# Will this change to a Trainium2 kernel pass its check?

The kernel runs 3 model parts in a row (vith, minicpm2, bitnet) on the 8 cores of one Trainium2 chip. It is written with Tile and Bass and kept as a source tree under src/, which a build step joins into one file. The check builds it, runs it in the instruction-level simulator with the race detector on, and compares the outputs with a reference. The source before the change passes.

## The change

~~~diff
--- a/src/common/exchange.py
+++ b/src/common/exchange.py
@@ -100,8 +100,6 @@
         start += n
         entry = rehearsal.sends[start - 1][1]
     return [k for k, _, _ in rehearsal.sends]
-def to_owners(out, src):
-    return Move(out, src, rearrange="R (S i) c f -> S (c i) R f")
 def partial(out, src):
     return Move(out, src, rearrange="R (S i) f -> S (R i) f")
 def rows_in_dram(out, src):
--- a/src/common/own.py
+++ b/src/common/own.py
@@ -1,21 +1,8 @@
 from src.common.env import BF16, F32, P
 from src.common.groups import OWN
-from src.common.weave import COLUMN, Pause, pe
+from src.common.weave import pe
 def block(ap, b, width):
     return ap[:, b * width : (b + 1) * width]
-def project_own(env, ring, own_t, w, kn, half, width):
-    out = []
-    for b in range(half // width):
-        ps = env.arena.bank(ring, [P, width])
-        for k in range(kn):
-            for g in range(2):
-                c0 = g * half + b * width
-                env.nc.tensor.matmul(ps[64 * g : 64 * g + 64, :], lhsT=own_t[:, k, :], rhs=w[:, k, c0 : c0 + width], start=k == 0, stop=k == kn - 1)
-            if k % 4 == 3:
-                yield pe(width, 4)
-        out.append(ps)
-        yield Pause(cost=(kn % 4) * width * COLUMN)
-    return out
 def sum_own(env, ring, parts, group, half, width):
     out = []
     for b in range(half // width):
@@ -39,9 +26,4 @@
     return column.unsqueeze(len(shape) - 1).to_broadcast(shape)
 def folds(column):
     return column.rearrange("p (g b) -> p g b", g=2)
-def turn_mix(env, ring, got, kd):
-    ps = env.arena.bank(ring, [P, kd, 64], BF16)
-    for k in range(kd):
-        env.nc.tensor.transpose(ps[:, k, :], got[:, k * P : (k + 1) * P], env.consts.ident[0:64, 0:64])
-    return ps
 
--- /dev/null
+++ b/src/common/partials.py
@@ -0,0 +1,15 @@
+from src.common.env import P
+from src.common.exchange import partial
+from src.common.mm import accumulate, over
+def project(env, name, group, ring, port, side, w, kn, width, block=512):
+    parts = []
+    for c in range(group.n):
+        part = env.arena.tile(f"{name}_part{group.name}", [P, width], slots=group.n)
+        for n0 in range(0, width, block):
+            n1 = min(n0 + block, width)
+            ps = env.arena.bank(ring, [P, n1 - n0])
+            yield from accumulate(env, ps[:], over(kn, lambda j: side(j, c), lambda j: w(j, n0, n1)), n1 - n0)
+            env.copy(part[:, n0:n1], ps[:])
+        parts.append(part)
+    port.send([partial(g[:], p[:]) for g, p in zip(port.tiles, parts)])
+
--- a/src/common/stream.py
+++ b/src/common/stream.py
@@ -1,6 +1,6 @@
 from src.common.env import BF16
 RING = 12
-RATE = 0.24e6
+RATE = 0.2e6
 LATENCY = 2.0
 BYTES = 2
 def columns(tile, src, parts):
--- a/src/minicpm2/attn.py
+++ b/src/minicpm2/attn.py
@@ -1,7 +1,7 @@
 from src.common.attend import attend
-from src.common.env import P
-from src.common.own import turn_mix
-from src.minicpm2.config import DH, KD, MY_Q
+from src.common.env import BF16, P
+from src.common.weave import Pause
+from src.minicpm2.config import DH, MY_Q
 PLACES = ((0, 0), (0, 64), (1, 0))
 def mix_of(env, group, rings, qkv):
     nc = env.nc
@@ -18,9 +18,14 @@
             units.append((scores, m + 1, lambda c: v[:, c, :], lambda i=i, h=h: mix[:, i, h * DH : (h + 1) * DH]))
     yield from attend(env, f"m{group.name}", rings, units, DH)
     return mix
-def own_mix(env, ring, got):
-    ps = turn_mix(env, ring, got[:].rearrange("p r f -> p (r f)"), KD)
-    mixT = env.arena.tile("m_mixT", [P, KD, 64], slots=2)
-    env.copy(mixT[:], ps[:])
+def turn_mix(env, group, rings, mix):
+    mixT = env.arena.tile(f"m_mixT{group.name}", [P, 2, group.width])
+    env.nc.vector.memset(mixT[64:128, 1, :], 0.0)
+    for j, n in enumerate((P, DH)):
+        ps = env.arena.bank(rings["t"], [n, group.width], BF16)
+        for c in range(group.n):
+            env.nc.tensor.transpose(ps[:, c * P : (c + 1) * P], mix[:, c, j * P : j * P + n], env.consts.ident[:])
+        env.copy(mixT[0:n, j, :], ps[:])
+    yield Pause(cost=0.1 + 0.1 * group.n, wait=0.5)
     return mixT
 
--- a/src/minicpm2/chain.py
+++ b/src/minicpm2/chain.py
@@ -1,8 +1,9 @@
-from src.common.exchange import Landing, to_owners
+from src.common.exchange import Landing
+from src.common.partials import project
 from src.common.weave import need, wait
 from src.minicpm2 import attn, entry, ffn, oproj, qkv
-from src.minicpm2.config import D, DH, KD, MY_Q
-LAG = {"input": {"A": 8.0, "B": 11.0}, "mix": {"0": 4.5, "1": 8.0}, "gather": {"0": 6.0, "1": 12.0}, "sum": {"0": 7.0, "1": 12.0}}
+from src.minicpm2.config import D, KD, KH
+LAG = {"input": {"A": 8.0, "B": 11.0}, "gather": {"0": 6.0, "1": 12.0}, "sum": {"0": 7.0, "1": 12.0}}
 def inputs(env, s, source, rings):
     y0, own = s.y0[source.name], 16 * source.n
     port = env.ports.open(f"m_in{source.name}", [Landing(f"m_hT{source.name}", [128, 8, KD * own])])
@@ -14,19 +15,21 @@
     env.done(f"qkv{source.name}")
 def rest(env, s, g, rings):
     t, own = s.tiles, 16 * g.n
-    port = env.ports.open(f"m_mix{g.name}", [Landing(f"m_gotmix{g.name}", [64, 8, MY_Q * DH], zero=True, view=lambda ap: ap[g.own, :, :])])
-    mix = yield from attn.mix_of(env, g, rings, s.mqkv)
-    port.send([to_owners(port.tile[g.own, :, :], mix[:])])
-    yield wait(LAG["mix"][g.name])
+    mixT = yield from attn.turn_mix(env, g, rings, (yield from attn.mix_of(env, g, rings, s.mqkv)))
+    yield need("m_wo")
+    got = env.ports.open(f"m_o{g.name}", [Landing(f"m_goto{g.name}{c}", [128, D]) for c in range(g.n)])
+    wo = t["m_wo"]
+    yield from project(env, "m_o", g, rings["mm"], got, lambda j, c: mixT[:, j, c * 128 : (c + 1) * 128], lambda j, n0, n1: wo[:, j, n0:n1], 2, D)
+    yield wait(LAG["sum"][g.name])
     ah = env.ports.open(f"m_h{g.name}", [Landing(f"m_h2T{g.name}", [128, 8, KD * own])])
-    yield need("m_wo")
-    x1 = yield from oproj.project_and_norm(env, g, rings, ah, attn.own_mix(env, rings["t"], port.tile), t["m_wo"], s.mx[int(g.name)], s.cols["m"]["g_m"])
+    x1 = yield from oproj.sum_and_norm(env, g, rings, ah, got.tiles, s.mx[int(g.name)], s.cols["m"]["g_m"])
     env.done(f"m_o{g.name}")
     yield wait(LAG["gather"][g.name])
     yield need("m_wup")
     hid = yield from ffn.hidden(env, g, rings["mm"], ah.tile, t["m_wgate"], t["m_wup"])
     got = env.ports.open(f"m_part{g.name}", [Landing(f"m_got{g.name}{c}", [128, D]) for c in range(g.n)])
-    yield from ffn.down(env, g, rings["mm"], got, hid, t["m_wdown"])
+    wd = t["m_wdown"]
+    yield from project(env, "m_d", g, rings["mm"], got, lambda j, c: hid[:, j, c * 128 : (c + 1) * 128], lambda j, n0, n1: wd[:, j, n0:n1], KH, D)
     env.done(f"m_part{g.name}")
     yield wait(LAG["sum"][g.name])
     s.y1[g.name] = yield from ffn.finish(env, g, rings["mm"], got.tiles, x1)
--- a/src/minicpm2/config.py
+++ b/src/minicpm2/config.py
@@ -11,6 +11,6 @@
 EIGHT = ("core_a", "core_b", "hbm")
 SHARDS = {
     "minicpm2_w_q": (None, EIGHT), "minicpm2_w_k": (None, EIGHT), "minicpm2_w_v": (None, EIGHT),
-    "minicpm2_w_gate": (None, EIGHT), "minicpm2_w_up": (None, EIGHT), "minicpm2_w_down": (EIGHT, None),
+    "minicpm2_w_o": (EIGHT, None), "minicpm2_w_gate": (None, EIGHT), "minicpm2_w_up": (None, EIGHT), "minicpm2_w_down": (EIGHT, None),
 }
 
--- a/src/minicpm2/ffn.py
+++ b/src/minicpm2/ffn.py
@@ -1,8 +1,7 @@
 from src.common.env import ACT, ALU, F32, P
-from src.common.exchange import partial
 from src.common.mm import accumulate, over
 from src.common.own import block, sum_own
-from src.minicpm2.config import BLOCK, D, DEPTH, HALF, HM, KD, KH
+from src.minicpm2.config import BLOCK, DEPTH, HALF, HM, KD, KH
 def hidden(env, group, ring, hT, wgate, wup):
     nc, tile, n = env.nc, env.arena.tile, group.width
     env.act_table("silu")
@@ -19,16 +18,6 @@
         yield from accumulate(env, up[:], over(KD, lambda k: wup[:, k, cols], lambda k: four[:, :, k, :]), n)
         nc.vector.tensor_tensor(group.in_order(hid[:, j, :]), group.gathered(act[:]), group.gathered(up[:]), ALU.mult)
     return hid
-def down(env, group, ring, port, hid, wdown):
-    nc, parts = env.nc, []
-    for c in range(group.n):
-        part = env.arena.tile(f"m_part{group.name}", [P, D], slots=group.n)
-        for n0 in range(0, D, 512):
-            ps = env.arena.bank(ring, [P, 512])
-            yield from accumulate(env, ps[:], over(KH, lambda j: hid[:, j, c * P : (c + 1) * P], lambda j: wdown[:, j, n0 : n0 + 512]), 512)
-            env.copy(part[:, n0 : n0 + 512], ps[:])
-        parts.append(part)
-    port.send([partial(g[:], p[:]) for g, p in zip(port.tiles, parts)])
 def finish(env, group, ring, gots, x1):
     y = env.arena.tile(f"m_y{group.name}", [P, HALF])
     for b, ps in enumerate((yield from sum_own(env, ring, gots, group, HALF, BLOCK))):
--- a/src/minicpm2/loads.py
+++ b/src/minicpm2/loads.py
@@ -6,10 +6,11 @@
     s.add("m_wqkv", [P, KD, 384], lambda t: [
         (t[:, :, c0:c1], ins[f"minicpm2_w_{n}"].rearrange("(k p) n -> p k n", p=P))
         for n, c0, c1 in (("q", 0, 192), ("k", 192, 256), ("k", 256, 320), ("v", 320, 384))])
-    s.add("m_wo", [P, KD, D], lambda t: columns(t, ins["minicpm2_w_o"].rearrange("(k p) n -> p k n", p=P), 12))
+    wo = ins["minicpm2_w_o"]
+    s.add("m_wo", [P, 2, D], lambda t: columns(t[:, 0, :], wo[0:128, :], 3) + columns(t[0:64, 1, :], wo[128:192, :], 3))
     for n in ("gate", "up"):
-        s.add(f"m_w{n}", [P, KD, MY_HID], lambda t, n=n: columns(t, ins[f"minicpm2_w_{n}"].rearrange("(k p) n -> p k n", p=P), 4))
-    s.add("m_wdown", [HM, KH, D], lambda t: columns(t, ins["minicpm2_w_down"].rearrange("(k p) n -> p k n", p=HM), 12))
+        s.add(f"m_w{n}", [P, KD, MY_HID], lambda t, n=n: columns(t, ins[f"minicpm2_w_{n}"].rearrange("(k p) n -> p k n", p=P), 2))
+    s.add("m_wdown", [HM, KH, D], lambda t: columns(t, ins["minicpm2_w_down"].rearrange("(k p) n -> p k n", p=HM), 6))
 def vectors(env, vecs):
     return dict(g_a=vecs.add(env.ins["minicpm2_g_a"][:]), g_m=vecs.add(env.ins["minicpm2_g_m"][:]))
 
--- a/src/minicpm2/oproj.py
+++ b/src/minicpm2/oproj.py
@@ -1,14 +1,14 @@
 from src.common.env import ALU, F32, P
 from src.common.norms import combine, inv_sqrt, square_sum
-from src.common.own import block, folds, project_own, turn_own, turned, wide
+from src.common.own import block, folds, sum_own, turn_own, turned, wide
 from src.common.weave import wait
 from src.minicpm2.config import BLOCK, D, DEPTH, HALF, KD
-def project_and_norm(env, group, rings, port, mixT, wo, x, gain):
+def sum_and_norm(env, group, rings, port, gots, x, gain):
     nc, tile = env.nc, env.arena.tile
     own = 16 * group.n
     x1, h, junk = tile(f"m_r{group.name}", [P, HALF], F32), tile("m_h2", [P, HALF], slots=2), tile("m_junk", [P, HALF], slots=2)
     stats = []
-    for b, ps in enumerate((yield from project_own(env, rings["mm"], mixT, wo, KD, HALF, BLOCK))):
+    for b, ps in enumerate((yield from sum_own(env, rings["mm"], gots, group, HALF, BLOCK))):
         st, xb = env.arena.small(), block(x1, b, BLOCK)
         nc.vector.scalar_tensor_tensor(xb, ps[:], DEPTH, block(x, b, BLOCK), ALU.mult, ALU.add)
         square_sum(env, xb, st[:], block(junk, b, BLOCK))
--- a/src/schedule.py
+++ b/src/schedule.py
@@ -30,7 +30,7 @@
     "warm": [0, 1],
 }
 X = {"mm": "x.mm", "s": "x.s", "t": "x.t"}
-SHOW = False
+SHOW = True
 SECTIONS = [4, 4, 4, 4, 4, 4]
 Y = {"mm": "y.mm", "s": "y.s", "t": "y.t"}
 def emit(tc, ins, outs):
@@ -65,7 +65,7 @@
     s.vecs[1].load()
     loads(env, s, ["v_rows", "v_wo"])
     table_inputs(env, s)
-    loads(env, s, ["v_wup", "v_wdown", "m_wqkv"])
+    loads(env, s, ["v_wup", "v_wdown"])
     env.ports = Ports(env, SECTIONS, env.arena.rehearsal)
     weave(env, [("loads", bulk(env, s)), ("a", express(env, s)), ("b", back(env, s)), ("out", outputs(env, s)), ("cache", cache(env, s))])
 def table_inputs(env, s):
@@ -79,17 +79,18 @@
     s.mqkv = m_qkv.homes(env)
     yield pe(128, 8)
 def bulk(env, s):
+    yield need("v_qkv")
+    loads(env, s, ["m_wqkv", "m_wo"])
+    env.nc.vector.memset(s.tiles["m_wo"][64:128, 1, :], 0.0)
     yield need("v_attnA")
-    loads(env, s, ["m_wo"])
-    yield need("v_oB")
-    loads(env, s, ["m_wgate", "m_wup", "m_wdown", "b_v"])
+    loads(env, s, ["m_wgate", "m_wup", "m_wdown"])
+    yield need("v_oA")
+    loads(env, s, ["b_v", "b_wqkv"])
     yield need("v_downB")
-    loads(env, s, ["b_wqkv", "b_wo"])
+    loads(env, s, ["b_wo", "b_wgate", "b_wup"])
     yield need("m_part0")
     s.qblk = b_attn.home(env)
     env.done("b_qblk")
-    yield need("m_o1")
-    loads(env, s, ["b_wgate", "b_wup"])
     yield need("b_attn")
     loads(env, s, ["b_wd"])
 def express(env, s):
--- a/src/vith/attn.py
+++ b/src/vith/attn.py
@@ -1,7 +1,7 @@
 from src.common.attend import attend
-from src.common.env import ALU, P
-from src.common.own import turn_mix, wide
-from src.vith.config import DH, KD, MY_HEADS
+from src.common.env import ACT, BF16, P
+from src.common.weave import Pause
+from src.vith.config import DH, MY_HEADS
 def mix_of(env, group, rings, qkv):
     qT, kT, v = qkv
     mix = env.arena.tile("v_mix", [P, group.n, MY_HEADS * DH], slots=2)
@@ -13,9 +13,13 @@
             units.append((scores, 4, lambda c, h=h: v[:, c, h * DH : (h + 1) * DH], lambda j=j, h=h: mix[:, j, h * DH : (h + 1) * DH]))
     yield from attend(env, f"v{group.name}", rings, units, DH)
     return mix
-def own_mix(env, ring, got, bv):
-    ps = turn_mix(env, ring, got[:].rearrange("p r f -> p (r f)"), KD)
-    mixT = env.arena.tile("v_mixT", [P, KD, 64], slots=2)
-    env.nc.vector.tensor_tensor(mixT[:], ps[:], wide(bv, [P, KD, 64]), ALU.add)
+def turn_mix(env, group, rings, mix, bv):
+    mixT = env.arena.tile(f"v_mixT{group.name}", [DH, MY_HEADS, group.width])
+    for h in range(MY_HEADS):
+        ps = env.arena.bank(rings["t"], [DH, group.width], BF16)
+        for c in range(group.n):
+            env.nc.tensor.transpose(ps[:, c * P : (c + 1) * P], mix[:, c, h * DH : (h + 1) * DH], env.consts.ident[:])
+        env.nc.scalar.activation(mixT[:, h, :], ps[:], ACT.Identity, bias=bv[0:DH, h : h + 1])
+    yield Pause(cost=0.3, wait=0.5)
     return mixT
 
--- a/src/vith/chain.py
+++ b/src/vith/chain.py
@@ -1,9 +1,10 @@
 from src.common.env import ALU, F32
-from src.common.exchange import Landing, to_owners
-from src.common.weave import Pause, wait
+from src.common.exchange import Landing
+from src.common.partials import project
+from src.common.weave import Pause, need, wait
 from src.vith import attn, ffn, ln_in, oproj, qkv
-from src.vith.config import D, DH, GROUPS, KD, MY_HEADS, SCALE
-LAG = {"mix": {"A": 5.0, "B": 8.0}, "gather": {"A": 8.0, "B": 10.0}, "sum": {"A": 9.0, "B": 11.0}}
+from src.vith.config import D, GROUPS, KD, KH, MY_HEADS, SCALE
+LAG = {"gather": {"A": 8.0, "B": 10.0}, "sum": {"A": 9.0, "B": 11.0}}
 def prologue(env, s):
     t, cols = s.tiles, s.cols["v"]
     out, hTs, hs = qkv.homes(env), [env.arena.tile("v_hT", [128, KD, g.width], slots=2) for g in GROUPS], []
@@ -28,19 +29,22 @@
     env.done("v_qkv")
 def chain(env, s, g, rings):
     t, cols, own = s.tiles, s.cols["v"], 16 * g.n
-    am = env.ports.open(f"v_mix{g.name}", [Landing(f"v_gotmix{g.name}", [64, 8, MY_HEADS * DH], zero=True, view=lambda ap: ap[g.own, :, :])])
     mix = yield from attn.mix_of(env, g, rings, s.vqkv)
-    am.send([to_owners(am.tile[g.own, :, :], mix[:])])
     env.done(f"v_attn{g.name}")
-    yield wait(LAG["mix"][g.name])
+    mixT = yield from attn.turn_mix(env, g, rings, mix, cols["bv"])
+    yield need("v_wo")
+    got = env.ports.open(f"v_o{g.name}", [Landing(f"v_goto{g.name}{c}", [128, D]) for c in range(g.n)])
+    wo = t["v_wo"]
+    yield from project(env, "v_o", g, rings["mm"], got, lambda h, c: mixT[:, h, c * 128 : (c + 1) * 128], lambda h, n0, n1: wo[:, h, n0:n1], MY_HEADS, D)
+    yield wait(LAG["sum"][g.name])
     ah = env.ports.open(f"v_h{g.name}", [Landing(f"v_h2T{g.name}", [128, 8, KD * own])])
-    mixT = attn.own_mix(env, rings["t"], am.tile, cols["bv"])
-    base2 = yield from oproj.project_and_norm(env, g, rings, ah, mixT, t["v_wo"], s.base, t["v_rows"][:, 1, :], cols)
+    base2 = yield from oproj.sum_and_norm(env, g, rings, ah, got.tiles, s.base, t["v_rows"][:, 1, :], cols)
     env.done(f"v_o{g.name}")
     yield wait(LAG["gather"][g.name])
     hid = yield from ffn.up(env, g, rings["mm"], ah.tile, t["v_wup"], cols["bup"])
     got = env.ports.open(f"v_part{g.name}", [Landing(f"v_got{g.name}{c}", [128, D]) for c in range(g.n)])
-    yield from ffn.down(env, g, rings["mm"], got, hid, t["v_wdown"])
+    wd = t["v_wdown"]
+    yield from project(env, "v_d", g, rings["mm"], got, lambda j, c: hid[:, j, c * 128 : (c + 1) * 128], lambda j, n0, n1: wd[:, j, n0:n1], KH, D)
     env.done(f"v_down{g.name}")
     yield wait(LAG["sum"][g.name])
     s.y0[g.name] = yield from ffn.finish(env, g, rings["mm"], got.tiles, base2)
--- a/src/vith/config.py
+++ b/src/vith/config.py
@@ -12,7 +12,7 @@
 SHARDS = {
     "vith_w_q": (None, EIGHT), "vith_b_q": (EIGHT,),
     "vith_w_k": (None, EIGHT), "vith_b_k": (EIGHT,),
-    "vith_w_v": (None, EIGHT),
+    "vith_w_v": (None, EIGHT), "vith_b_v": (EIGHT,), "vith_w_o": (EIGHT, None),
     "vith_w_up": (None, EIGHT), "vith_b_up": (EIGHT,),
     "vith_w_down": (EIGHT, None),
 }
--- a/src/vith/ffn.py
+++ b/src/vith/ffn.py
@@ -1,8 +1,7 @@
 from src.common.env import ACT, ALU, P
-from src.common.exchange import partial
 from src.common.mm import accumulate, over
 from src.common.own import block, sum_own
-from src.vith.config import BLOCK, D, HALF, KD, KH
+from src.vith.config import BLOCK, HALF, KD, KH
 def up(env, group, ring, hT, wup, bup):
     env.act_table("gelu")
     hid, own = env.arena.tile("v_hid", [P, KH, group.width], slots=2), 16 * group.n
@@ -13,16 +12,6 @@
         env.act_table("gelu")
         env.nc.scalar.activation(group.in_order(hid[:, j, :]), group.gathered(ps[:]), ACT.Gelu_apprx_tanh, bias=bup[:, j : j + 1])
     return hid
-def down(env, group, ring, port, hid, wdown):
-    nc, parts = env.nc, []
-    for c in range(group.n):
-        part = env.arena.tile("v_part", [P, D], slots=4)
-        for n0, n1 in ((0, 512), (512, 1024), (1024, 1280)):
-            ps = env.arena.bank(ring, [P, n1 - n0])
-            yield from accumulate(env, ps[:], over(KH, lambda j: hid[:, j, c * P : (c + 1) * P], lambda j: wdown[:, j, n0:n1]), n1 - n0)
-            env.copy(part[:, n0:n1], ps[:])
-        parts.append(part)
-    port.send([partial(g[:], p[:]) for g, p in zip(port.tiles, parts)])
 def finish(env, group, ring, gots, base):
     y = env.arena.tile("v_y0", [P, HALF], slots=2)
     for b, ps in enumerate((yield from sum_own(env, ring, gots, group, HALF, BLOCK))):
--- a/src/vith/loads.py
+++ b/src/vith/loads.py
@@ -1,16 +1,16 @@
 from concourse import bass
 from src.common.env import P
 from src.common.stream import columns
-from src.vith.config import D, DH, HALF, KD, KH
+from src.vith.config import D, DH, HALF, KD, KH, MY_HEADS
 def add(env):
     ins, s = env.ins, env.stream
     for m in range(4):
         s.add(f"v_x{m}", [P, D], lambda t, m=m: [(t[:], ins["vith_x"][m * P : (m + 1) * P, :])], item="v_x", slots=4)
     for n in ("q", "k", "v"):
         s.add(f"v_w{n}", [P, KD, 160], lambda t, n=n: [(t[:], ins[f"vith_w_{n}"].rearrange("(k p) n -> p k n", p=P))])
-    s.add("v_wo", [P, KD, D], lambda t: columns(t, ins["vith_w_o"].rearrange("(k p) n -> p k n", p=P), 10))
-    s.add("v_wup", [P, KD, 640], lambda t: columns(t, ins["vith_w_up"].rearrange("(k p) n -> p k n", p=P), 5))
-    s.add("v_wdown", [P, KH, D], lambda t: columns(t, ins["vith_w_down"].rearrange("(k p) n -> p k n", p=P), 10))
+    s.add("v_wo", [DH, MY_HEADS, D], lambda t: columns(t, ins["vith_w_o"].rearrange("(h p) n -> p h n", p=DH), 5))
+    s.add("v_wup", [P, KD, 640], lambda t: columns(t, ins["vith_w_up"].rearrange("(k p) n -> p k n", p=P), 2))
+    s.add("v_wdown", [P, KH, D], lambda t: columns(t, ins["vith_w_down"].rearrange("(k p) n -> p k n", p=P), 5))
     s.add("v_rows", [P, 2, HALF], lambda t: [
         (t[64 * g : 64 * g + 64, i, :], ins[f"vith_b_{n}"][g * HALF : (g + 1) * HALF].partition_broadcast(64))
         for i, n in enumerate(("o", "down")) for g in range(2)])
@@ -24,11 +24,10 @@
 def early_vectors(env, vecs):
     ins = env.ins
     g_a, b_a = vecs.add(ins["vith_g_a"][:]), vecs.add(ins["vith_b_a"][:])
-    bk, bq = vecs.add(ins["vith_b_k"][:], DH), vecs.add(ins["vith_b_q"][:], DH)
-    return dict(g_a=g_a, b_a=b_a, bq=bq, bk=bk)
+    bk, bq, bv = (vecs.add(ins[f"vith_b_{n}"][:], DH) for n in "kqv")
+    return dict(g_a=g_a, b_a=b_a, bq=bq, bk=bk, bv=bv)
 def vectors(env, vecs):
     ins = env.ins
     g_m, b_m = vecs.add(ins["vith_g_m"][:]), vecs.add(ins["vith_b_m"][:])
-    bv, bup = vecs.add(ins["vith_b_v"][:]), vecs.add(ins["vith_b_up"][:])
-    return dict(g_m=g_m, b_m=b_m, bv=bv, bup=bup)
+    return dict(g_m=g_m, b_m=b_m, bup=vecs.add(ins["vith_b_up"][:]))
 
--- a/src/vith/oproj.py
+++ b/src/vith/oproj.py
@@ -1,18 +1,18 @@
 from src.common.env import ALU, F32, P
 from src.common.norms import combine, ln_scale, square_sum
-from src.common.own import block, folds, project_own, turn_own, turned, wide
+from src.common.own import block, folds, sum_own, turn_own, turned, wide
 from src.common.weave import wait
 from src.vith.config import BLOCK, D, HALF, KD
 def residual(env, x_own, b_o):
     base = env.arena.tile("v_base", [P, HALF], F32)
     env.nc.vector.tensor_tensor(base[:], x_own[:], b_o, ALU.add)
     return base
-def project_and_norm(env, group, rings, port, mixT, wo, base, b_down, cols):
+def sum_and_norm(env, group, rings, port, gots, base, b_down, cols):
     nc, tile = env.nc, env.arena.tile
     own = 16 * group.n
     x1, h, junk = tile("v_x1", [P, HALF], F32, slots=2), tile("v_h2", [P, HALF], slots=2), tile("v_junk", [P, HALF], slots=2)
     stats = []
-    for b, ps in enumerate((yield from project_own(env, rings["mm"], mixT, wo, KD, HALF, BLOCK))):
+    for b, ps in enumerate((yield from sum_own(env, rings["mm"], gots, group, HALF, BLOCK))):
         st, xb = env.arena.small(2), block(x1, b, BLOCK)
         nc.vector.scalar_tensor_tensor(xb, ps[:], 1.0, block(base, b, BLOCK), ALU.mult, ALU.add, accum_out=st[:, 0:1])
         square_sum(env, xb, st[:, 1:2], block(junk, b, BLOCK))
~~~

## Review

The diff moves m_wqkv into bulk, gates it and m_wo, which bulk already loaded behind v_attnA, on v_qkv, and also changes gates for b_* loads. The hunks of src/schedule.py raise this: which weave tasks run, in what order, and where is m_wqkv loaded, so that a load could come after its reader?

~~~text
$ cat -n src/schedule.py | sed -n '1,80p'
1	from types import SimpleNamespace
2	from src.bitnet import attn as b_attn
3	from src.bitnet import cache as b_cache
4	from src.bitnet import chain as b_chain
5	from src.bitnet import entry as b_entry
6	from src.bitnet import loads as b_loads
7	from src.bitnet import rope as b_rope
8	from src.common.arena import Arena
9	from src.common.consts import Consts
10	from src.common.env import Env
11	from src.common.exchange import Ports, plan_sections
12	from src.common.output import gather_rows, store_rows
13	from src.common.rehearsal import Ghost, Rehearsal
14	from src.common.rope import swap_matrix, table, table_load
15	from src.common.stream import Stream
16	from src.common.vectors import Vectors
17	from src.common.weave import need, pe, weave
18	from src.minicpm2 import chain as m_chain
19	from src.minicpm2 import entry as m_entry
20	from src.minicpm2 import loads as m_loads
21	from src.minicpm2 import qkv as m_qkv
22	from src.minicpm2.config import G0, G1
23	from src.vith import chain as v_chain
24	from src.vith import loads as v_loads
25	from src.vith.config import A, B
26	from src.vith.config import HALF as V_HALF
27	BANKS = {
28	    "x.mm": [0, 1], "x.s": [2], "x.t": [3], "y.mm": [4, 5], "y.s": [6], "y.t": [7],
29	    "xy.mm": [0, 1, 4, 5], "xy.s": [2, 6], "xy.t": [3, 7], "z": [6],
30	    "warm": [0, 1],
31	}
32	X = {"mm": "x.mm", "s": "x.s", "t": "x.t"}
33	SHOW = False
34	SECTIONS = [4, 4, 4, 4, 4, 4]
35	Y = {"mm": "y.mm", "s": "y.s", "t": "y.t"}
36	def emit(tc, ins, outs):
37	    ghost, rehearsal = Ghost(), Rehearsal()
38	    program(Env(ghost, ghost, ins, outs, Arena(BANKS, rehearsal), 0))
39	    sends = plan_sections(rehearsal, SECTIONS)
40	    if SHOW:
41	        print("MODEL", [(k, round(t, 1)) for k, (t, _), _ in rehearsal.sends], {k: round(v, 1) for k, v in rehearsal.events.items()})
42	        print("IDLE", round(sum(i[1] for i in rehearsal.idle), 1), [(round(t, 1), round(d, 1), who) for t, d, who in rehearsal.idle if d > 1.5])
43	    with tc.sbuf_pool(name="arena", bufs=1) as sbuf, tc.psum_pool(name="banks", bufs=1) as psum:
44	        pid = tc.nc.gpsimd.partition_id()
45	        with tc.manual_schedule():
46	            program(Env(tc, tc.nc, ins, outs, Arena(BANKS, rehearsal, sbuf, psum, sends), pid))
47	def loads(env, s, names):
48	    for name in names:
49	        s.tiles[name] = env.stream.load(name)
50	def program(env):
51	    s = SimpleNamespace(tiles={}, y0={}, y1={})
52	    env.stream = Stream(env)
53	    v_loads.add(env)
54	    m_loads.add(env)
55	    b_loads.add(env)
56	    env.consts = Consts(env)
57	    s.vecs = (Vectors(env, "early", env.nc.scalar), Vectors(env, "late", env.nc.sync))
58	    s.cols = {"v": v_loads.early_vectors(env, s.vecs[0])}
59	    s.vecs[0].load()
60	    env.consts.more(env)
61	    loads(env, s, ["v_x0", "v_wk", "v_x1", "v_wq", "v_x2", "v_wv", "v_x3"])
62	    s.tiles["v_xown"] = v_loads.own_rows(env)
63	    s.cols["v"].update(v_loads.vectors(env, s.vecs[1]))
64	    s.cols.update(m=m_loads.vectors(env, s.vecs[1]), b=b_loads.vectors(env, s.vecs[1]))
65	    s.vecs[1].load()
66	    loads(env, s, ["v_rows", "v_wo"])
67	    table_inputs(env, s)
68	    loads(env, s, ["v_wup", "v_wdown", "m_wqkv"])
69	    env.ports = Ports(env, SECTIONS, env.arena.rehearsal)
70	    weave(env, [("loads", bulk(env, s)), ("a", express(env, s)), ("b", back(env, s)), ("out", outputs(env, s)), ("cache", cache(env, s))])
71	def table_inputs(env, s):
72	    s.nat = {n: table_load(env, env.ins[f"minicpm2_{n}"], 512, 32) for n in ("cos", "sin")}
73	    s.cs = b_rope.load(env)
74	def tables(env, s):
75	    s.vecs[1].turn()
76	    s.rope = (table(env, "x.t", "m_cos", s.nat["cos"], 512, 32), table(env, "x.t", "m_sin", s.nat["sin"], 512, 32), swap_matrix(env, "swap32", 32))
77	    s.rot = b_rope.rotation(env, s.cs)
78	    s.mx = m_entry.homes(env)
79	    s.mqkv = m_qkv.homes(env)
80	    yield pe(128, 8)
~~~

Lines 61-70 show v_wo issued before weave and m_wqkv now leaving line 68 for bulk; lines 74-80 turn vector set 1 inside a weave task. They do not show the readers of m_wqkv. Following bulk further in the same file: what do the bulk gates wait on, and does any task there call need for m_wqkv?

~~~text
$ cat -n src/schedule.py | sed -n '80,155p'
80	    yield pe(128, 8)
81	def bulk(env, s):
82	    yield need("v_attnA")
83	    loads(env, s, ["m_wo"])
84	    yield need("v_oB")
85	    loads(env, s, ["m_wgate", "m_wup", "m_wdown", "b_v"])
86	    yield need("v_downB")
87	    loads(env, s, ["b_wqkv", "b_wo"])
88	    yield need("m_part0")
89	    s.qblk = b_attn.home(env)
90	    env.done("b_qblk")
91	    yield need("m_o1")
92	    loads(env, s, ["b_wgate", "b_wup"])
93	    yield need("b_attn")
94	    loads(env, s, ["b_wd"])
95	def express(env, s):
96	    yield from v_chain.prologue(env, s)
97	    yield from v_chain.chain(env, s, A, X)
98	    yield from m_chain.inputs(env, s, A, X)
99	    yield from m_chain.rest(env, s, G0, X)
100	    yield from b_chain.chain(env, s, X)
101	def back(env, s):
102	    yield need("v_qkv")
103	    yield from v_chain.chain(env, s, B, Y)
104	    yield from m_chain.inputs(env, s, B, Y)
105	    yield need("qkvA")
106	    yield from m_chain.rest(env, s, G1, Y)
107	def outputs(env, s):
108	    yield need("v_attnA")
109	    yield from tables(env, s)
110	    for event, name, y, g, out, half, again in (
111	        ("b_in", "y10", s.y1, G0, env.outs[1], 768, 1024), ("b_new", "y0A", s.y0, A, env.outs[0], V_HALF, 0),
112	        ("y0B", "y0B", s.y0, B, env.outs[0], V_HALF, 0), ("y11", "y11", s.y1, G1, env.outs[1], 768, 0)):
113	        yield need(event)
114	        rows = yield from gather_rows(env, f"rows_{name}", y[g.name], g, half, again)
115	        if again:
116	            s.x2 = b_entry.residual(env, rows)
117	            env.done("x2")
118	        store_rows(env, rows, out, g, half)
119	def cache(env, s):
120	    yield need("v_oB")
121	    s.kT = b_cache.home(env)
122	    nat = [env.stream.load(f"b_kn{i}") for i in range(4)]
123	    for i in range(12):
124	        yield need(f"b_kn{i}")
125	        yield b_cache.turn(env, "z", s.kT, nat[i], i)
126	        if i < 8:
127	            nat.append(env.stream.load(f"b_kn{i + 4}"))
128	    env.done("b_kT")
~~~

Lines 81-94 show the gates of bulk before the change: v_attnA, v_oB, v_downB, m_part0, m_o1 and b_attn. By lines 107-109, set 1 of the vectors is turned after v_attnA. They do not show need("m_wqkv"). The diff moves bv, cut into rows of DH values, into the early vectors made at line 58. How does Vectors place, load and turn an added vector, and how many rows fit?

~~~text
$ cat -n src/common/vectors.py | sed -n '1,45p'
1	from src.common.env import BF16, F32, P
2	class Vectors:
3	    def __init__(self, env, name, queue):
4	        self.env, self.queue = env, queue
5	        self.rows = env.arena.tile(f"{name}_rows", [P, P])
6	        self.cols = env.arena.tile(f"{name}_cols", [P, P], F32)
7	        self.moves = []
8	        self.used = 0
9	    def add(self, vec, width=P):
10	        n = vec.shape[0] // width
11	        first, self.used = self.used, self.used + n
12	        assert self.used <= P
13	        self.moves.append((self.rows[first : first + n, 0:width], vec.rearrange("(k w) -> k w", w=width)))
14	        return self.cols[:, first : first + n]
15	    def add_at(self, row, col, vec):
16	        self.moves.append((self.rows[row : row + 1, col : col + vec.shape[0]], vec.rearrange("(k w) -> k w", k=1)))
17	    def load(self):
18	        self.env.nc.vector.memset(self.rows[:], 0.0)
19	        for out, src in self.moves:
20	            self.queue.dma_start(out=out, in_=src)
21	    def turn(self):
22	        env, nc = self.env, self.env.nc
23	        ps = env.arena.bank("x.t", [P, P], BF16)
24	        nc.tensor.transpose(ps[:], self.rows[:], env.consts.ident[:])
25	        nc.vector.tensor_copy(self.cols[:], ps[:])
~~~

The moved bv, read as cols["bv"] in the chain hunk, also depends on when its set is turned. In src/vith/chain.py: where does the prologue turn set 0, and which lines copy or index the columns afterwards?

~~~text
$ cat -n src/vith/chain.py | sed -n '1,50p'
1	from src.common.env import ALU, F32
2	from src.common.exchange import Landing, to_owners
3	from src.common.weave import Pause, wait
4	from src.vith import attn, ffn, ln_in, oproj, qkv
5	from src.vith.config import D, DH, GROUPS, KD, MY_HEADS, SCALE
6	LAG = {"mix": {"A": 5.0, "B": 8.0}, "gather": {"A": 8.0, "B": 10.0}, "sum": {"A": 9.0, "B": 11.0}}
7	def prologue(env, s):
8	    t, cols = s.tiles, s.cols["v"]
9	    out, hTs, hs = qkv.homes(env), [env.arena.tile("v_hT", [128, KD, g.width], slots=2) for g in GROUPS], []
10	    for m in range(2):
11	        hs.append(ln_in.norm(env, t[f"v_x{m}"]))
12	        if m == 0:
13	            s.vecs[0].turn()
14	            cols["bq_s"] = env.arena.tile("v_bqs", [128, MY_HEADS], F32)
15	            env.nc.vector.tensor_scalar(cols["bq_s"][:], cols["bq"], SCALE, None, ALU.mult)
16	    env.warm(6.0)
17	    ln_in.turn(env, hs[0:2], hTs[0], cols["g_a"], cols["b_a"])
18	    for m in range(2, 4):
19	        hs.append(ln_in.norm(env, t[f"v_x{m}"]))
20	    yield Pause(cost=12.0)
21	    yield from qkv.project_qk(env, GROUPS[0], hTs[0], t["v_wq"], t["v_wk"], cols, out)
22	    ln_in.turn(env, hs[2:4], hTs[1], cols["g_a"], cols["b_a"])
23	    yield from qkv.project_v(env, GROUPS[0], hTs[0], t["v_wv"], out)
24	    yield from qkv.project_qk(env, GROUPS[1], hTs[1], t["v_wq"], t["v_wk"], cols, out)
25	    yield from qkv.project_v(env, GROUPS[1], hTs[1], t["v_wv"], out)
26	    s.base = oproj.residual(env, t["v_xown"], t["v_rows"][:, 0, :])
27	    s.vqkv = out
28	    env.done("v_qkv")
29	def chain(env, s, g, rings):
30	    t, cols, own = s.tiles, s.cols["v"], 16 * g.n
31	    am = env.ports.open(f"v_mix{g.name}", [Landing(f"v_gotmix{g.name}", [64, 8, MY_HEADS * DH], zero=True, view=lambda ap: ap[g.own, :, :])])
32	    mix = yield from attn.mix_of(env, g, rings, s.vqkv)
33	    am.send([to_owners(am.tile[g.own, :, :], mix[:])])
34	    env.done(f"v_attn{g.name}")
35	    yield wait(LAG["mix"][g.name])
36	    ah = env.ports.open(f"v_h{g.name}", [Landing(f"v_h2T{g.name}", [128, 8, KD * own])])
37	    mixT = attn.own_mix(env, rings["t"], am.tile, cols["bv"])
38	    base2 = yield from oproj.project_and_norm(env, g, rings, ah, mixT, t["v_wo"], s.base, t["v_rows"][:, 1, :], cols)
39	    env.done(f"v_o{g.name}")
40	    yield wait(LAG["gather"][g.name])
41	    hid = yield from ffn.up(env, g, rings["mm"], ah.tile, t["v_wup"], cols["bup"])
42	    got = env.ports.open(f"v_part{g.name}", [Landing(f"v_got{g.name}{c}", [128, D]) for c in range(g.n)])
43	    yield from ffn.down(env, g, rings["mm"], got, hid, t["v_wdown"])
44	    env.done(f"v_down{g.name}")
45	    yield wait(LAG["sum"][g.name])
46	    s.y0[g.name] = yield from ffn.finish(env, g, rings["mm"], got.tiles, base2)
47	    env.done(f"y0{g.name}")
~~~

Vectors.load zeroes all rows and turn transposes the whole set before line 17 of the chain, so the early bv columns are set in prologue at line 13, ahead of chain. Hazards to follow: sections and receive counts when mix sends become part sends, landing bytes, SBUF space, PSUM banks, m_wo order. What does exchange.py do per send and landing?

~~~text
$ cat -n src/common/exchange.py | sed -n '1,80p'
1	from contextlib import ExitStack
2	from dataclasses import dataclass, field
3	from src.common.env import BF16, RANKS
4	from src.common.rehearsal import Ghost
5	GROUP = [list(range(RANKS))]
6	SETTLE = 14.0
7	@dataclass
8	class Landing:
9	    name: str
10	    shape: list
11	    dtype: object = BF16
12	    zero: bool = False
13	    dram: bool = False
14	    view: object = None
15	    def make(self, env):
16	        if self.dram:
17	            return env.nc.dram_tensor(self.name, self.shape, self.dtype, addr_space="Shared")
18	        tile = env.arena.tile(self.name, self.shape, self.dtype)
19	        if self.zero:
20	            env.nc.vector.memset(tile[:], 0.0)
21	        return tile
22	    def written(self, tile):
23	        whole = tile[tuple(slice(None) for _ in self.shape)]
24	        return self.view(whole) if self.view else whole
25	@dataclass
26	class Move:
27	    out: object
28	    src: object
29	    repeat: str = None
30	    rearrange: str = None
31	    sizes: dict = None
32	@dataclass
33	class Port:
34	    key: str
35	    landings: list
36	    ports: object = None
37	    tiles: list = field(default_factory=list)
38	    sem: object = None
39	    @property
40	    def tile(self):
41	        return self.tiles[0]
42	    def send(self, moves):
43	        self.ports.send(self, moves)
44	    def gather(self, src):
45	        out = self.landings[0].written(self.tile)
46	        self.send([Move(out, src, repeat="R p f -> S p R f")])
47	class Ports:
48	    def __init__(self, env, sizes, rehearsal=None):
49	        self.env, self.sizes, self.rehearsal = env, sizes, rehearsal
50	        self.known, self.sent, self.section, self.stack = {}, 0, -1, ExitStack()
51	        if rehearsal is None:
52	            self.order = env.arena.sends
53	            self.enter()
54	    def open(self, key, landings):
55	        if self.rehearsal:
56	            port = self.known[key] = Port(key, landings, self)
57	            port.first = self.rehearsal.now
58	            port.tiles = [l.make(self.env) for l in landings]
59	            port.notes = self.rehearsal.tiles[-sum(not l.dram for l in landings) :] if any(not l.dram for l in landings) else []
60	            self.rehearsal.landings[key] = landings
61	            return port
62	        return self.known.setdefault(key, Port(key, landings, self))
63	    def enter(self):
64	        self.section += 1
65	        start = sum(self.sizes[: self.section])
66	        keys = self.order[start : start + self.sizes[self.section]] if self.section < len(self.sizes) else []
67	        if not keys:
68	            return
69	        outs = []
70	        for key in keys:
71	            port = self.known.setdefault(key, Port(key, self.env.arena.landings[key], self))
72	            port.tiles = [l.make(self.env) for l in port.landings]
73	            outs += [l.written(t) for l, t in zip(port.landings, port.tiles)]
74	        self.cc = self.stack.enter_context(self.env.tc.collective(replica_groups=GROUP, shared_outs=outs, sems=len(keys), stream=f"s{self.section % 2}"))
75	        for key, sem in zip(keys, self.cc.sems):
76	            self.known[key].sem = sem
77	    def send(self, port, moves):
78	        self.sent += 1
79	        if self.rehearsal:
80	            self.rehearsal.sends.append((port.key, self.rehearsal.now, port.notes))
~~~

The ports and tiles in the diff all take their bytes from env.arena, with names and slots. src/common/arena.py is used in src/schedule.py lines 38 and 46: how is a tile placed, and what fails when bytes run out?

~~~text
$ cat -n src/common/arena.py | sed -n '1,80p'
1	from random import Random
2	from concourse import mybir
3	from src.common.env import BF16, F32
4	from src.common.rehearsal import Ghost
5	CAPACITY = 212800
6	ALIGN = 32
7	BANK = 2048
8	def size_of(note):
9	    n = mybir.dt.size(note["dtype"])
10	    for d in note["shape"][1:]:
11	        n *= d
12	    return -(-n // ALIGN) * ALIGN
13	def items_of(notes):
14	    items = {}
15	    for n in notes:
16	        key, size = (n["name"], n["slot"]), size_of(n)
17	        old = items.get(key, (0, n["first"], n["last"]))
18	        items[key] = (max(size, old[0]), min(n["first"], old[1]), max(n["last"], old[2]))
19	    return [(k, *v) for k, v in items.items()]
20	def place(notes, tries=400):
21	    items = items_of(notes)
22	    span = max(i[3] for i in items)[0]
23	    best = None
24	    for n in range(tries):
25	        rng = Random(n)
26	        life, noise = (n % 8) / 4, 0.0 if n < 8 else 0.6
27	        weight = lambda i: i[1] * (1 + life * (i[3][0] - i[2][0]) / span) * (1 + noise * rng.random())
28	        offsets, failed = place_in_order(sorted(items, key=lambda i: (-weight(i), i[0])))
29	        if not failed:
30	            return offsets
31	        best = failed if best is None or failed[1] < best[1] else best
32	    key, size, first, last = best
33	    raise AssertionError(f"arena: no room for {key} ({size} bytes, {first}..{last}): {crowd(items, first, last)}")
34	def place_in_order(items):
35	    done, offsets = [], {}
36	    for key, size, first, last in items:
37	        at = 0
38	        for start, end, f, l in sorted(done):
39	            if f <= last and first <= l and start < at + size and at < end:
40	                at = end
41	        if at + size > CAPACITY:
42	            return None, (key, size, first, last)
43	        done.append((at, at + size, first, last))
44	        offsets[key] = at
45	    return offsets, None
46	def crowd(items, first, last):
47	    moments = sorted({i[2] for i in items if first <= i[2] <= last} | {first})
48	    total, when = max((sum(i[1] for i in items if i[2] <= t <= i[3]), t) for t in moments)
49	    alive = sorted(((i[1], i[0][0]) for i in items if i[2] <= when <= i[3]), reverse=True)
50	    return f"{total} bytes at {when}: {alive[:24]}"
51	class Arena:
52	    def __init__(self, rings, rehearsal, sbuf=None, psum=None, sends=()):
53	        self.rings, self.sbuf, self.psum = rings, sbuf, psum
54	        self.rehearsal = None if sbuf else rehearsal
55	        self.offsets = place(rehearsal.tiles) if sbuf else None
56	        self.sends, self.landings = sends, rehearsal.landings
57	        self.turns = {}
58	    def tile(self, name, shape, dtype=BF16, slots=1):
59	        if self.rehearsal:
60	            return self.rehearsal.tile(name, shape, dtype, slots)
61	        turn = self.turns[name] = self.turns.get(name, -1) + 1
62	        return self.sbuf.tile(shape, dtype, name=name, tag=f"{name}_{turn}", offset=self.offsets[name, turn % slots])
63	    def small(self, width=1, dtype=F32):
64	        return self.tile("small", [128, width], dtype, slots=48)
65	    def bank(self, ring, shape, dtype=F32):
66	        if self.rehearsal:
67	            return Ghost(None, list(shape))
68	        turn = self.turns[ring] = self.turns.get(ring, -1) + 1
69	        bank = self.rings[ring][turn % len(self.rings[ring])]
70	        return self.psum.tile(shape, dtype, name=f"ps_{ring}", tag=f"ps_{ring}_{turn}", offset=bank * BANK)
~~~

Arena lines 20-49 place by rehearsal lifetime under 212800 bytes and assert on failure; exchange lines 63-76 make landing tiles when a section is entered, four sends each. They do not show the widening of a landing's life. How do the remaining lines of exchange.py close a section, order sends and widen lifetimes?

~~~text
$ cat -n src/common/exchange.py | sed -n '77,115p'
77	    def send(self, port, moves):
78	        self.sent += 1
79	        if self.rehearsal:
80	            self.rehearsal.sends.append((port.key, self.rehearsal.now, port.notes))
81	            for m in moves:
82	                m.out(m.src)
83	                m.src._touch(SETTLE)
84	            return
85	        assert self.order[self.sent - 1] == port.key, (self.order[self.sent - 1], port.key)
86	        total = 0
87	        for m in moves:
88	            total += self.cc.remote_dma_broadcast_einops(m.out, m.src, remote_sem=port.sem, repeat=m.repeat, rearrange=m.rearrange, sizes=m.sizes)
89	        self.cc.wait_inc(port.sem, total, acquire=[l.written(t) for l, t in zip(port.landings, port.tiles)])
90	        if self.sent == sum(self.sizes[: self.section + 1]):
91	            self.stack.close()
92	            self.enter()
93	def plan_sections(rehearsal, sizes):
94	    assert sum(sizes) == len(rehearsal.sends), f"{len(rehearsal.sends)} sends: {[k for k, _, _ in rehearsal.sends]}"
95	    start, entry = 0, (0.0, 0)
96	    for n in sizes:
97	        for _, _, notes in rehearsal.sends[start : start + n]:
98	            for note in notes:
99	                note["first"] = min(note["first"], entry)
100	        start += n
101	        entry = rehearsal.sends[start - 1][1]
102	    return [k for k, _, _ in rehearsal.sends]
103	def to_owners(out, src):
104	    return Move(out, src, rearrange="R (S i) c f -> S (c i) R f")
105	def partial(out, src):
106	    return Move(out, src, rearrange="R (S i) f -> S (R i) f")
107	def rows_in_dram(out, src):
108	    return Move(out, src, repeat="R (c i) f -> S c R i f", sizes={"i": 16})
~~~

The diff adds turned copies and partial tiles of the o projection, whose lives come from the rehearsal, and changes the events that bulk needs. src/common/weave.py and src/common/rehearsal.py are named by the imports of src/schedule.py. Which lines of src/common/rehearsal.py record a tile's life?

~~~text
$ grep -rnE . src/common/rehearsal.py
1:class Ghost:
2:    def __init__(self, touch=None, shape=None):
3:        self._touch, self.shape = touch, shape
4:    def _next(self, *args, **named):
5:        for one in (self, *args, *named.values()):
6:            if isinstance(one, Ghost) and one._touch:
7:                one._touch()
8:        return Ghost(self._touch, self.shape)
9:    def __getattr__(self, name):
10:        if name.startswith("__"):
11:            raise AttributeError(name)
12:        return Ghost(self._touch, self.shape)
13:    __call__ = __getitem__ = __add__ = __radd__ = _next
14:    def __enter__(self):
15:        return self
16:    def __exit__(self, *_):
17:        return False
18:    def __iter__(self):
19:        return iter((self,))
20:class Rehearsal:
21:    def __init__(self):
22:        self.time, self.position, self.tiles, self.turns = 0.0, 0, [], {}
23:        self.sends, self.landings, self.events, self.idle = [], {}, {}, []
24:    @property
25:    def now(self):
26:        return self.time, self.position
27:    def tile(self, name, shape, dtype, slots):
28:        self.position += 1
29:        self.turns[name] = turn = self.turns.get(name, -1) + 1
30:        note = {"name": name, "slot": turn % slots, "slots": slots, "shape": list(shape), "dtype": dtype, "first": self.now, "last": self.now}
31:        self.tiles.append(note)
32:        def touch(longer=0.0):
33:            self.position += 1
34:            note["last"] = max(note["last"], (self.time + longer, self.position))
35:        return Ghost(touch, list(shape))
~~~

The changed bulk hunk loads m_wqkv and memsets m_wo after its load is issued. src/common/stream.py is in the diff and holds load. Does load issue the transfer at once, on which queue, and when is the event that need waits for set?

~~~text
$ cat -n src/common/stream.py | sed -n '1,60p'
1	from src.common.env import BF16
2	RING = 12
3	RATE = 0.24e6
4	LATENCY = 2.0
5	BYTES = 2
6	def columns(tile, src, parts):
7	    n = src.shape[-1] // parts
8	    last = (slice(None),) * (len(src.shape) - 1)
9	    return [(tile[(*last, slice(i * n, (i + 1) * n))], src[(*last, slice(i * n, (i + 1) * n))]) for i in range(parts)]
10	class Stream:
11	    def __init__(self, env):
12	        self.env = env
13	        self.sems = [env.tc.alloc_semaphore(f"stream{i}") for i in range(RING)]
14	        self.turn = 0
15	        self.free = 0.0
16	        self.loads = {}
17	    def add(self, name, shape, pieces, item=None, slots=1):
18	        self.loads[name] = (item or name, shape, pieces, slots)
19	    def load(self, *names, queue=None):
20	        env = self.env
21	        engine = queue or env.nc.sync
22	        tiles = []
23	        for name in names:
24	            item, shape, pieces, slots = self.loads.pop(name)
25	            tile = env.arena.tile(item, shape, BF16, slots)
26	            sem = self.sems[self.turn % RING]
27	            self.turn += 1
28	            moves = pieces(tile)
29	            with env.tc.tile_critical(name=f"load_{name}", done={(sem, 16 * len(moves)): [tile[:]]}):
30	                for dst, src in moves:
31	                    engine.dma_start(out=dst, in_=src).then_inc(sem, 16)
32	            tiles.append(tile)
33	            size = BYTES
34	            for n in shape:
35	                size *= n
36	            self.free = max(self.free, env.now) + size / RATE
37	            env.done(name, self.free + LATENCY)
38	        return tiles if len(names) > 1 else tiles[0]
~~~

Lines 23-31 of stream.py rotate 12 semaphores and pass tile_critical a done count; exchange lines 85-92 take sends in model order; rehearsal lines 30-35 set lives, though need's code was not among those lines. Ring reuse moves with the load order, so which text in docs says what done does when a semaphore is used again or another writer follows?

~~~text
$ grep -rnE 'tile_critical|done=|manual_schedule|reuse|overlapping offset|offset=' docs
(library or docs, not printed)
~~~

The grep pointed to docs/trainium-docs/programming-models/02-tile.md lines 118-176 for critical sections, where line 147 lets several sections use one semaphore, and by line 48 the first write to a tile placed by offset waits for the last use of tiles written earlier on those bytes. What do lines 135-180 say orders a later section on the same semaphore when earlier loads on it may be unfinished?

~~~text
$ cat -n docs/trainium-docs/programming-models/02-tile.md | sed -n '135,180p'
(library or docs, not printed)
~~~

For sections with done=, lines 147 and 157 say that the values of a listed semaphore are counted from section entry and that the body's increment waits for the previous section's count, which settles the 12-semaphore ring of this core's own loads. The diff removes helpers and imports by name. Does any line in src outside the changed hunks still use project_own, turn_mix, to_owners or COLUMN, and who uses z, xy and x.t banks and m_wqkv?

~~~text
$ grep -rnE 'project_own|turn_mix|to_owners|COLUMN|common\.own|m_wqkv|"z"|"xy|"x\.t"|def sum_own|need\("|MY_Q|zero=True' src
src/minicpm2/chain.py:1:from src.common.exchange import Landing, to_owners
src/minicpm2/chain.py:4:from src.minicpm2.config import D, DH, KD, MY_Q
src/minicpm2/chain.py:12:    yield need("m_wqkv")
src/minicpm2/chain.py:13:    yield from qkv.project(env, source, rings, port.tile, s.tiles["m_wqkv"], s.rope, s.mqkv)
src/minicpm2/chain.py:17:    port = env.ports.open(f"m_mix{g.name}", [Landing(f"m_gotmix{g.name}", [64, 8, MY_Q * DH], zero=True, view=lambda ap: ap[g.own, :, :])])
src/minicpm2/chain.py:19:    port.send([to_owners(port.tile[g.own, :, :], mix[:])])
src/minicpm2/chain.py:22:    yield need("m_wo")
src/minicpm2/chain.py:26:    yield need("m_wup")
src/minicpm2/config.py:5:MY_Q = 3
src/minicpm2/attn.py:3:from src.common.own import turn_mix
src/minicpm2/attn.py:4:from src.minicpm2.config import DH, KD, MY_Q
src/minicpm2/attn.py:9:    mix = env.arena.tile(f"m_mix{group.name}", [P, group.n, MY_Q * DH])
src/minicpm2/attn.py:22:    ps = turn_mix(env, ring, got[:].rearrange("p r f -> p (r f)"), KD)
src/minicpm2/ffn.py:4:from src.common.own import block, sum_own
src/minicpm2/loads.py:6:    s.add("m_wqkv", [P, KD, 384], lambda t: [
src/minicpm2/entry.py:3:from src.common.own import folds, turn_own, turned, wide
src/minicpm2/oproj.py:3:from src.common.own import block, folds, project_own, turn_own, turned, wide
src/minicpm2/oproj.py:11:    for b, ps in enumerate((yield from project_own(env, rings["mm"], mixT, wo, KD, HALF, BLOCK))):
src/schedule.py:28:    "x.mm": [0, 1], "x.s": [2], "x.t": [3], "y.mm": [4, 5], "y.s": [6], "y.t": [7],
src/schedule.py:29:    "xy.mm": [0, 1, 4, 5], "xy.s": [2, 6], "xy.t": [3, 7], "z": [6],
src/schedule.py:32:X = {"mm": "x.mm", "s": "x.s", "t": "x.t"}
src/schedule.py:68:    loads(env, s, ["v_wup", "v_wdown", "m_wqkv"])
src/schedule.py:76:    s.rope = (table(env, "x.t", "m_cos", s.nat["cos"], 512, 32), table(env, "x.t", "m_sin", s.nat["sin"], 512, 32), swap_matrix(env, "swap32", 32))
src/schedule.py:82:    yield need("v_attnA")
src/schedule.py:84:    yield need("v_oB")
src/schedule.py:86:    yield need("v_downB")
src/schedule.py:88:    yield need("m_part0")
src/schedule.py:91:    yield need("m_o1")
src/schedule.py:93:    yield need("b_attn")
src/schedule.py:102:    yield need("v_qkv")
src/schedule.py:105:    yield need("qkvA")
src/schedule.py:108:    yield need("v_attnA")
src/schedule.py:120:    yield need("v_oB")
src/schedule.py:125:        yield b_cache.turn(env, "z", s.kT, nat[i], i)
src/common/weave.py:2:COLUMN = 0.52e-3
src/common/weave.py:14:    return Pause(cost=max(columns * COLUMN, FLOOR) * count, bulk=bulk)
src/common/vectors.py:23:        ps = env.arena.bank("x.t", [P, P], BF16)
src/common/env.py:9:COLUMN, WARM = 0.52e-3, 0.3
src/common/env.py:40:        for _ in range(int(idle * WARM / (512 * COLUMN))):
src/common/own.py:3:from src.common.weave import COLUMN, Pause, pe
(64 lines in all)
~~~

The capped grep showed 40 of 64 lines; none of those printed shows a removed helper used outside the files the diff edits, but it proves no complete list, and bank users stay partly open. Does the changed kernel build and match the reference?

## Verdict

1. The change projects each core's own heads with a row shard of w_o and exchanges partial sums instead of mixes; loads start at other gates.
2. Late vectors are turned in outputs after v_attnA (schedule.py 108-109, 75). The new turn_mix reads bv right at that event, but bv now sits in the early set, turned in prologue (vith/chain.py 13). g_m and bup are read after the sum wait; their order behind the turn is likely.
3. bv fills two rows of 80 in rows that load zeroes (vectors.py 18), so bv[0:DH, h] matches head h.
4. m_wo rows 64-127 of slice 1 and the same rows of mixT are zeroed. The memset follows the load in program order.
5. Stream semaphores rotate over 12 loads (stream.py 26), but with done= the values of a listed semaphore start at section entry, and the body's increments wait for the previous section's count (02-tile.md 147, 157).
6. The mix send becomes one o send per chain, so the total of 24 stays; landings start at section entry (exchange.py 93-102).
7. SBUF placement follows rehearsed lives (arena.py 20-45). The fit with earlier bitnet loads is open; the smaller wo tiles likely leave room.
8. Banks at yields (x.t, z, xy) were not fully read. They stay open, and are likely harmless because turn_mix yields after its copies.
9. The heaviest risk is step 2, and it comes out safe.

Forecast: passes.

## The check

~~~text
tile_stack_vith_minicpm2_bitnet.py: 45 modules, 1522 lines
Relative error of output 0 in the simulator: 3.750e-03
Relative error of output 1 in the simulator: 4.217e-03
Relative error of output 2 in the simulator: 7.161e-03
1 passed
~~~

## What the pass rests on

The check passed with errors of 3.750e-03, 4.217e-03 and 7.161e-03, so it builds and matches. The choice of the early set for bv is the candidate, since late vectors are turned in outputs. In src/common/weave.py: can another task run between env.done for v_attnA and turn_mix when no yield stands between them?

~~~text
$ cat -n src/common/weave.py | sed -n '1,75p'
1	from dataclasses import dataclass
2	COLUMN = 0.52e-3
3	FLOOR = 0.06
4	IDLE = 1.5
5	@dataclass
6	class Pause:
7	    cost: float = 0.0
8	    wait: float = 0.0
9	    need: str = None
10	    vec: float = 0.0
11	    heavy: bool = False
12	    bulk: bool = False
13	def pe(columns, count=1, bulk=False):
14	    return Pause(cost=max(columns * COLUMN, FLOOR) * count, bulk=bulk)
15	def wait(us):
16	    return Pause(wait=us)
17	def need(event):
18	    return Pause(need=event)
19	def weave(env, streams):
20	    now, vector = env.now, 0.0
21	    left = {n: [g, now, None, False, False] for n, g in streams}
22	    while left:
23	        starts = {}
24	        for n, one in left.items():
25	            if one[2] in env.events:
26	                one[1], one[2] = max(one[1], env.events[one[2]]), None
27	            if one[2] is None:
28	                starts[n] = max(one[1], vector) if one[3] else one[1]
29	        assert starts, f"streams wait for { {n: one[2] for n, one in left.items()} }"
30	        name = min((n for n in starts if starts[n] <= now), key=lambda n: left[n][4], default=None)
31	        if name is None:
32	            name = min(starts, key=starts.get)
33	            if env.arena.rehearsal:
34	                env.arena.rehearsal.idle.append((now, starts[name] - now, {n: round(starts[n] - now, 1) if n in starts else one[2] for n, one in left.items()}))
35	            if starts[name] - now > IDLE:
36	                env.warm(starts[name] - now)
37	            now = starts[name]
38	        env.tick(now)
39	        try:
40	            p = next(left[name][0])
41	        except StopIteration:
42	            del left[name]
43	            continue
44	        vector = max(vector, now) + p.vec
45	        now += p.cost
46	        left[name][1:] = [now + p.wait, p.need, p.heavy, p.bulk]
47	    return now
~~~

The order of turn_mix against the late turn also rests on the body of turn_mix in the changed src/vith/attn.py. Does any yield precede its read of bv, and which engine reads it?

~~~text
$ cat -n src/vith/attn.py | sed -n '1,26p'
1	from src.common.attend import attend
2	from src.common.env import ACT, BF16, P
3	from src.common.weave import Pause
4	from src.vith.config import DH, MY_HEADS
5	def mix_of(env, group, rings, qkv):
6	    qT, kT, v = qkv
7	    mix = env.arena.tile("v_mix", [P, group.n, MY_HEADS * DH], slots=2)
8	    units = []
9	    for j, m in enumerate(group.chunks):
10	        for h in range(MY_HEADS):
11	            def scores(ps, m=m, h=h):
12	                env.nc.tensor.matmul(ps[:], lhsT=qT[:, h, m * P : (m + 1) * P], rhs=kT[:, h, :], start=True, stop=True)
13	            units.append((scores, 4, lambda c, h=h: v[:, c, h * DH : (h + 1) * DH], lambda j=j, h=h: mix[:, j, h * DH : (h + 1) * DH]))
14	    yield from attend(env, f"v{group.name}", rings, units, DH)
15	    return mix
16	def turn_mix(env, group, rings, mix, bv):
17	    mixT = env.arena.tile(f"v_mixT{group.name}", [DH, MY_HEADS, group.width])
18	    for h in range(MY_HEADS):
19	        ps = env.arena.bank(rings["t"], [DH, group.width], BF16)
20	        for c in range(group.n):
21	            env.nc.tensor.transpose(ps[:, c * P : (c + 1) * P], mix[:, c, h * DH : (h + 1) * DH], env.consts.ident[:])
22	        env.nc.scalar.activation(mixT[:, h, :], ps[:], ACT.Identity, bias=bv[0:DH, h : h + 1])
23	    yield Pause(cost=0.3, wait=0.5)
24	    return mixT
~~~

The patch would move bv between the two vector functions of src/vith/loads.py. What are their exact lines now, and do they keep the width of DH for each vector?

~~~text
$ cat -n src/vith/loads.py | sed -n '20,34p'
20	        for c in range(4):
21	            p = 64 * g + 16 * c
22	            env.nc.gpsimd.dma_start(out=t[p : p + 16, :], in_=env.ins["vith_x"][bass.ds(env.pid * 16 + 128 * c, 16), g * HALF : (g + 1) * HALF])
23	    return t
24	def early_vectors(env, vecs):
25	    ins = env.ins
26	    g_a, b_a = vecs.add(ins["vith_g_a"][:]), vecs.add(ins["vith_b_a"][:])
27	    bk, bq, bv = (vecs.add(ins[f"vith_b_{n}"][:], DH) for n in "kqv")
28	    return dict(g_a=g_a, b_a=b_a, bq=bq, bk=bk, bv=bv)
29	def vectors(env, vecs):
30	    ins = env.ins
31	    g_m, b_m = vecs.add(ins["vith_g_m"][:]), vecs.add(ins["vith_b_m"][:])
32	    return dict(g_m=g_m, b_m=b_m, bup=vecs.add(ins["vith_b_up"][:]))
~~~

The lines answer that no other task can run there: weave.py line 40 resumes a task only at a yield, and turn_mix reads bv through nc.scalar.activation at line 22 before its yield at line 23. In loads.py only line 27, for bk, bq and bv, passes DH; the other vectors take the default width. What does the check report when bv alone returns to the late set?

The safety rests on bv lying in the early vectors, whose turn runs in prologue. The late set is turned by outputs, which starts only after v_attnA. Chain A sets that event and issues turn_mix without a yield between, so its activation reads bv first. With bv in the late set, the activation at line 22 of src/vith/attn.py is issued ahead of the tensor_copy that writes late_cols. The bias should be unwritten SBUF.

~~~diff
--- a/src/vith/loads.py
+++ b/src/vith/loads.py
@@ -24,10 +24,11 @@
 def early_vectors(env, vecs):
     ins = env.ins
     g_a, b_a = vecs.add(ins["vith_g_a"][:]), vecs.add(ins["vith_b_a"][:])
-    bk, bq, bv = (vecs.add(ins[f"vith_b_{n}"][:], DH) for n in "kqv")
-    return dict(g_a=g_a, b_a=b_a, bq=bq, bk=bk, bv=bv)
+    bk, bq = (vecs.add(ins[f"vith_b_{n}"][:], DH) for n in "kq")
+    return dict(g_a=g_a, b_a=b_a, bq=bq, bk=bk)
 def vectors(env, vecs):
     ins = env.ins
     g_m, b_m = vecs.add(ins["vith_g_m"][:]), vecs.add(ins["vith_b_m"][:])
-    return dict(g_m=g_m, b_m=b_m, bup=vecs.add(ins["vith_b_up"][:]))
+    bv = vecs.add(ins["vith_b_v"][:], DH)
+    return dict(g_m=g_m, b_m=b_m, bv=bv, bup=vecs.add(ins["vith_b_up"][:]))
 
~~~

The run should stop on an uninitialized read of late_cols by the Activation engine at src/vith/attn.py line 22, or the build may refuse the read of an unwritten tile.

~~~text
tile_stack_vith_minicpm2_bitnet.py: 45 modules, 1523 lines
E   concourse.bass_interp.WorkerFailure: Worker process crashed during simulation: 1 (exit code 1), 2 (exit code 1), 3 (exit code 1), 4 (exit code 1), 5 (exit code 1), 6 (exit code 1), 7 (exit code 1), 8 (exit code 1)
E   Worker 1 raised RuntimeError: Attempt to read data for sbuf tensor late_cols_116 (id: 12) accessed memory that's uninitialized [len(self.mem_ids) = 374]
E   caused by RuntimeError: in instruction I-654: OpDebugInfo(OpDebugInfoData { op_name: None, tensorizer_id: None, filename: Some("tile_stack_vith_minicpm2_bitnet.py"), lineno: Some(1192), bass_funcname: Some("vith_attn__turn_mix"), kernel_name: Some("test_tile_stack_vith_minicpm2_bitnet:timed_kernel"), 
E   (The other workers' errors are in this exception's `raised`, and on stderr.)
1 failed
~~~

## Why

In the changed kernel, turn_mix in src/vith/attn.py reads bv in its activation, with no yield between chain A's env.done for v_attnA and that read. The outputs task, which turns the late vectors, waits for that event. The change puts bv in the early set, which prologue turns before chain A starts, and that version passed. With only bv moved to the late set, the check failed: worker 1 reported an uninitialized read of late_cols in vith_attn__turn_mix. The message does not name the chain. The runs do not isolate the SBUF fit, the PSUM banks or the m_wo memset.

In these runs, the read of bv held where the turn that fills its columns was issued ahead of it, and failed where it was issued behind.

Read before the verdict: src/schedule.py:1-80, src/schedule.py:80-155, src/common/vectors.py:1-45, src/vith/chain.py:1-50, src/common/exchange.py:1-80, src/common/arena.py:1-80, src/common/exchange.py:77-115, src/common/stream.py:1-60, docs/trainium-docs/programming-models/02-tile.md:135-180.
